# Will this change to a Trainium2 kernel pass its check?

The kernel runs 3 model parts in a row (tinystar, lstm, stablelm) on the 8 cores of one Trainium2 chip. It is written with Tile and Bass and kept as a source tree under src/, which a build step joins into one file. The check builds it, runs it in the instruction-level simulator with the race detector on, and compares the outputs with a reference. The source before the change passes.

## The change

~~~diff
--- a/src/common/norm.py
+++ b/src/common/norm.py
@@ -1,15 +1,21 @@
 from src.common.types import ALU, F32, P
 STATS, MOMENTS = 6, 2
-def normalize(core, out, x, width, eps, tag, chunk=384):
-    arena, nc = core.arena, core.nc
-    n = width // chunk
-    stats = arena.tile("small", [P, n, STATS], F32, at=0, name=f"{tag}_stats")
-    for i in range(n):
-        nc.vector.bn_stats(stats[:, i, :], x[:, i * chunk : (i + 1) * chunk])
-    moments = arena.tile("small", [P, MOMENTS], F32, at=128, name=f"{tag}_moments")
-    nc.vector.bn_aggr(moments[:], stats[:])
-    rstd = arena.tile("small", [P, 1], F32, at=160, name=f"{tag}_rstd")
-    nc.gpsimd.tensor_scalar(rstd[:], moments[:, 1:2], eps, None, ALU.add)
-    nc.gpsimd.tensor_tensor(rstd[:], rstd[:], core.half[:], ALU.pow)
-    nc.vector.tensor_scalar(out, x, moments[:, 0:1], rstd[:], ALU.subtract, ALU.mult)
+class Stats:
+    def __init__(self, core, x, width, tag, chunk=384):
+        self.core, self.x, self.chunk, self.tag, self.taken = core, x, chunk, tag, 0
+        self.tile = core.arena.tile("small", [P, width // chunk, STATS], F32, at=0, name=f"{tag}_stats")
+    def take(self):
+        i = self.taken
+        self.core.nc.vector.bn_stats(self.tile[:, i, :], self.x[:, i * self.chunk : (i + 1) * self.chunk])
+        self.taken += 1
+    def normalize(self, out, eps):
+        core, nc, arena = self.core, self.core.nc, self.core.arena
+        while self.taken < self.tile.shape[1]:
+            self.take()
+        moments = arena.tile("small", [P, MOMENTS], F32, at=128, name=f"{self.tag}_moments")
+        nc.vector.bn_aggr(moments[:], self.tile[:])
+        rstd = arena.tile("small", [P, 1], F32, at=160, name=f"{self.tag}_rstd")
+        nc.gpsimd.tensor_scalar(rstd[:], moments[:, 1:2], eps, None, ALU.add)
+        nc.gpsimd.tensor_tensor(rstd[:], rstd[:], core.half[:], ALU.pow)
+        nc.vector.tensor_scalar(out, self.x, moments[:, 0:1], rstd[:], ALU.subtract, ALU.mult)
 
--- a/src/common/vectors.py
+++ b/src/common/vectors.py
@@ -14,7 +14,7 @@
         view = self.rows[:].rearrange("n (p k) -> n k p", k=self.blocks)
         for k in range(self.blocks):
             core.nc.tensor.transpose(bank[:, k, :], view[:, k, :], core.consts.eye[0:n, 0:n])
-        core.nc.vector.tensor_copy(self.tile[:], bank[:])
+        core.nc.scalar.copy(self.tile[:], bank[:])
     def at(self, name, i, j):
         row = self.first[name] + i
         return self.tile[:, j, row : row + 1]
--- a/src/schedule.py
+++ b/src/schedule.py
@@ -36,17 +36,20 @@
             ])
         keys = Keys(core, "turn_keys")
         def idle(norm):
-            if norm == "m0":
+            if norm == "a0":
+                core.gains.turn("total")
+            elif norm == "m0":
                 first.extend(lstm_state.turn_state(core, *late[0], keys.role, "narrow"))
                 first.append(lstm_weights.turn_gate_biases(core, "up"))
+                core.stable_gains.turn("queries")
+                core.warm(4, "total")
             elif norm == "a1":
-                core.stable_gains.turn("total")
                 keys.turn_groups(1, "SS")
+                core.warm(3, "up_in")
             elif norm == "m1":
                 keys.turn_groups(1, "SS")
-        x, lstm_input = tinystar.run(core, x, load_rest, idle)
-        y0 = handover.round_output(core, x)
-        lstm_input.send_first(y0)
+                core.warm(5, "total")
+        y0, lstm_input = tinystar.run(core, x, load_rest, idle)
         keys.role = "late"
         core.nc.scalar.preload_act_table(ACT.Exp)
         core.stream.run_ahead(30)
--- a/src/stablelm/project.py
+++ b/src/stablelm/project.py
@@ -1,5 +1,5 @@
 from src.common.matmul import accumulate
-from src.common.norm import normalize
+from src.common.norm import Stats
 from src.common.types import ACT, ALU, BF16, F32, P, X
 from src.stablelm.config import BLOCKS, EPS, HEAD, HEADS, MINE, ROTARY, SEQS, UNIQUE
 def take_rows(core, rows):
@@ -10,7 +10,7 @@
     return x
 def normed(core, x):
     xn = core.arena.tile("sxn", [P, UNIQUE], BF16, name="sxn")
-    normalize(core, xn[:], x[:], UNIQUE, EPS, "s", chunk=512)
+    Stats(core, x[:], UNIQUE, "s", chunk=512).normalize(xn[:], EPS)
     return xn
 def turned(core, xn):
     arena, nc = core.arena, core.nc
--- a/src/tinystar/ffn.py
+++ b/src/tinystar/ffn.py
@@ -1,6 +1,6 @@
 from src.common.exchange import PairExchange
 from src.common.matmul import accumulate
-from src.common.types import ACT, ALU, BF16, F32, P
+from src.common.types import ACT, BF16, F32, P
 from src.tinystar.config import HIDDEN, KT, TOKENS, WIDTH
 from src.tinystar.output import HALVES
 from src.tinystar.weights import CHUNKS
@@ -8,8 +8,9 @@
 PER_BANK = 3
 def open_exchange(core, i):
     h = core.arena.tile("h_in", [P, KT, TOKENS], BF16, name=f"h_in{i}")
-    sums = core.arena.tile("partial_in", [P, WIDTH], F32, name=f"partial_in{i}")
-    return PairExchange(core, [h[:], sums[:]]), h, sums
+    sums = [core.arena.tile("sums_in", [P, WIDTH // 2], BF16, at=WIDTH * n, name=f"sums_in{i}{n}") for n in range(2)]
+    outs = [h, *sums]
+    return PairExchange(core, [out[:] for out in outs]), outs
 def up(core, i, h, weights, hid, role):
     nc = core.nc
     for group in range(BLOCKS // PER_BANK):
@@ -21,32 +22,35 @@
         for j in blocks:
             bias = core.gains.at("b_up", CHUNKS * i + j // KT, j % KT)
             nc.scalar.activation(hid[:, j, :], bank[:, j % PER_BANK, :], ACT.Gelu_apprx_tanh, bias=bias)
-def down(core, i, weights, hid, role, half, bias=False):
-    lo, hi = HALVES[half]
+def down(core, i, weights, hid, role, half, first=None, between=None):
+    nc, (lo, hi) = core.nc, HALVES[half]
     bank = core.arena.bank(role, [P, WIDTH // 2], F32, turn=half, name=f"{role}{i}_bank{half}")
     pairs = [(hid[:, k, :], weights[k // KT][:, k % KT, lo:hi]) for k in range(BLOCKS)]
-    if bias:
-        pairs.insert(0, (core.consts.ones[0:1, 0:TOKENS], core.rows.at("b_down", WIDTH * i + lo, hi - lo)))
-    accumulate(core.nc, bank[:], pairs)
+    if first:
+        pairs.insert(0, first)
+    accumulate(nc, bank[:], pairs[: BLOCKS // 2], stop=False)
+    if between:
+        between()
+    accumulate(nc, bank[:], pairs[BLOCKS // 2 :], start=False, stop=first is None)
     return bank
-def feed_forward(core, i, x, h, exchange, h_in, sums_in):
+def feed_forward(core, i, h, exchange, outs, finish, between=None):
     arena, nc = core.arena, core.nc
     core.stream.open(f"h{i}", exchange.send(h[:], 0))
     own, other = (arena.tile("hid", [P, BLOCKS, TOKENS], BF16, at=3072 * n, name=f"hid{i}{n}") for n in range(2))
     ups = [core.stream.get(f"up{i}{j}", ahead=0) for j in range(CHUNKS)]
     downs = [core.stream.get(f"down{i}{j}", ahead=0) for j in range(CHUNKS)]
-    core.stream.run_ahead(4)
+    core.stream.run_ahead(8)
     up(core, i, h, ups, own, "up")
-    up(core, i, h_in, ups, other, "up_in")
-    partial = arena.tile("partial", [P, WIDTH], F32, name=f"partial{i}")
+    up(core, i, outs[0], ups, other, "up_in")
     for half, copy in enumerate((nc.vector.tensor_copy, nc.scalar.copy)):
-        lo, hi = HALVES[half]
-        copy(partial[:, lo:hi], down(core, i, downs, other, "down_in", half)[:])
-    core.stream.open(f"sums{i}", exchange.send(partial[:], 1))
-    banks = [down(core, i, downs, own, "down", half, bias=True) for half in range(2)]
-    core.stream.run_ahead(4)
+        partial = arena.tile("partial", [P, WIDTH // 2], BF16, at=WIDTH * half, name=f"partial{i}{half}")
+        copy(partial[:], down(core, i, downs, other, "down_in", half)[:])
+        marks = exchange.send(partial[:], 1 + half)
+    core.stream.open(f"sums{i}", marks)
+    core.stream.run_ahead(8)
     for half, (lo, hi) in enumerate(HALVES):
-        nc.vector.tensor_tensor(x[:, lo:hi], x[:, lo:hi], banks[half][:], ALU.add)
-        if half == 0:
-            nc.vector.tensor_tensor(x[:], x[:], sums_in[:], ALU.add)
+        bias = core.consts.ones[0:1, 0:TOKENS], core.rows.at("b_down", WIDTH * i + lo, hi - lo)
+        bank = down(core, i, downs, own, "down", half, bias, between if half else None)
+        nc.tensor.matmul(bank[:], core.consts.eye[:], outs[1 + half][:], start=False, stop=True)
+        finish(half, bank)
 
--- a/src/tinystar/handover.py
+++ b/src/tinystar/handover.py
@@ -1,12 +1,29 @@
 from src.common.exchange import Exchange, store_on_first
-from src.common.types import BF16, P
+from src.common.types import ALU, BF16, P
 from src.tinystar.config import KT, TOKENS, WIDTH
+from src.tinystar.output import HALVES
 FIRST, STEP = 32, 12
 PARTS = [(0, 2), *((t, t + 1) for t in range(2, 8))]
-def round_output(core, x):
-    y0 = core.arena.tile("y0", [P, WIDTH], BF16, name="y0")
-    core.nc.vector.tensor_copy(y0[:], x[:])
-    return y0
+class End:
+    def __init__(self, core, x):
+        self.core, self.x = core, x
+        self.y0 = core.arena.tile("y0", [P, WIDTH], BF16, name="y0")
+        self.bank = None
+    def finish(self, half, bank):
+        lo, hi = HALVES[half]
+        self.core.nc.vector.tensor_tensor(self.y0[:, lo:hi], self.x[:, lo:hi], bank[:], ALU.add)
+        if half:
+            self.turn(range(KT // 2, KT))
+    def turn_first(self):
+        self.bank = self.core.arena.bank("narrow", [P, KT, TOKENS], BF16, turn=0, name="y0t_bank")
+        self.turn(range(KT // 2))
+    def turn(self, blocks):
+        for k in blocks:
+            self.core.nc.tensor.transpose(self.bank[:, k, :], self.y0[:, k * P : (k + 1) * P], self.core.consts.eye[:])
+    def send(self):
+        lstm_input = Input(self.core)
+        lstm_input.send_first(self.bank)
+        return self.y0, lstm_input
 class Input:
     def __init__(self, core):
         self.core, self.tiles, self.packed, at = core, [], [], 0
@@ -17,11 +34,8 @@
         self.exchange = Exchange(core, [self.out(0)])
     def out(self, part):
         return self.tiles[part][:].rearrange("p r k m -> p r (k m)")
-    def send_first(self, y0):
-        arena, nc, at = self.core.arena, self.core.nc, 0
-        bank = arena.bank("narrow", [P, KT, TOKENS], BF16, turn=0, name="y0t_bank")
-        for k in range(KT):
-            nc.tensor.transpose(bank[:, k, :], y0[:, k * P : (k + 1) * P], self.core.consts.eye[:])
+    def send_first(self, bank):
+        arena, nc = self.core.arena, self.core.nc
         lo, hi = FIRST, FIRST + STEP * PARTS[0][1]
         first = arena.tile("y0t", [P, KT, hi - lo], BF16, at=0, name="y0t_first")
         nc.vector.tensor_copy(first[:], bank[:, :, lo:hi])
--- a/src/tinystar/layer.py
+++ b/src/tinystar/layer.py
@@ -1,12 +1,14 @@
+from functools import partial
 from concourse import bass
-from src.common.types import BF16, F32, P
+from src.common.norm import Stats
+from src.common.types import ALU, BF16, F32, P
 from src.common.exchange import Exchange
 from src.tinystar.attend import Attention
 from src.tinystar.config import HEAD, HEADS, LAYERS, TOKENS, WIDTH
-from src.tinystar.handover import Input
+from src.tinystar.handover import End
 from src.tinystar.project import keys_and_values, normed, queries
 from src.tinystar.ffn import feed_forward, open_exchange
-from src.tinystar.output import attention_output
+from src.tinystar.output import HALVES, attention_output
 def load_tokens(core, ins):
     raw = core.arena.tile("x_first", [P, WIDTH], BF16, name="x_first")
     rows = ins["tinystar_x"].rearrange("(m c) d -> c m d", c=8)
@@ -26,17 +28,18 @@
 def run(core, x, load_rest, idle):
     raw, x = x, core.arena.tile("x", [P, WIDTH], F32, name="x")
     core.warm(26, "wide")
+    stats = Stats(core, raw[:], WIDTH, "a0")
     for i in range(LAYERS):
         every = core.arena.tile("kv_all", [P, 8, 2 * HEAD], BF16, name=f"kv_all{i}")
         exchange = Exchange(core, [every[:]])
-        before = None if i else lambda: core.gains.turn("total")
-        h = normed(core, x if i else raw, i, "g_a", "b_a", f"a{i}", before)
+        h = normed(core, stats, i, "g_a", "b_a", lambda: idle(f"a{i}"))
         if i == 0:
             core.nc.scalar.copy(x[:], raw[:])
             qt, kt = padded(core)
         keys_and_values(core, i, h, every, exchange)
-        exchange, h_in, sums_in = open_exchange(core, i)
-        core.warm(3, "turn_keys")
+        exchange, outs = open_exchange(core, i)
+        if i == 0:
+            core.warm(3, "turn_keys")
         queries(core, i, h, qt)
         attention = Attention(core, i, qt, kt)
         if i == 0:
@@ -45,12 +48,17 @@
             load_rest()
         attention.take(every)
         mix = attention.run()
-        attention_output(core, i, x, mix)
-        idle(f"m{i}")
-        h = normed(core, x, i, "g_m", "b_m", f"m{i}")
-        feed_forward(core, i, x, h, exchange, h_in, sums_in)
-        if i == LAYERS - 1:
-            lstm_input = Input(core)
-        idle(f"a{i + 1}")
-    return x, lstm_input
+        stats = Stats(core, x[:], WIDTH, f"m{i}")
+        attention_output(core, i, x, mix, stats)
+        h = normed(core, stats, i, "g_m", "b_m", lambda: idle(f"m{i}"))
+        if i < LAYERS - 1:
+            stats = Stats(core, x[:], WIDTH, f"a{i + 1}")
+            feed_forward(core, i, h, exchange, outs, partial(add, core, x, stats))
+    end = End(core, x)
+    feed_forward(core, i, h, exchange, outs, end.finish, end.turn_first)
+    return end.send()
+def add(core, x, stats, half, bank):
+    lo, hi = HALVES[half]
+    core.nc.vector.tensor_tensor(x[:, lo:hi], x[:, lo:hi], bank[:], ALU.add)
+    stats.take()
 
--- a/src/tinystar/output.py
+++ b/src/tinystar/output.py
@@ -2,12 +2,14 @@
 from src.common.types import ALU, F32, P
 from src.tinystar.config import PAIRS, TOKENS, WIDTH
 HALVES = columns(WIDTH, WIDTH // 2)
-def attention_output(core, i, x, mix):
+def attention_output(core, i, x, mix, stats):
     w, nc = core.stream.get(f"o{i}"), core.nc
-    core.warm(4, "total")
-    for turn, (lo, hi) in enumerate(HALVES):
-        bank = core.arena.bank("queries", [P, WIDTH // 2], F32, turn=turn, name=f"o{i}_bank{turn}")
-        pairs = [(mix[:, k, :], w[:, k, lo:hi]) for k in range(PAIRS)]
-        accumulate(nc, bank[:], pairs + [(core.consts.ones[0:1, 0:TOKENS], core.rows.at("b_o", WIDTH * i + lo, hi - lo))])
+    banks = [core.arena.bank("queries", [P, WIDTH // 2], F32, turn=n, name=f"o{i}_bank{n}") for n in range(2)]
+    for bank, (lo, hi) in zip(banks, HALVES):
+        nc.tensor.matmul(bank[:], core.consts.ones[0:1, 0:TOKENS], core.rows.at("b_o", WIDTH * i + lo, hi - lo), start=True, stop=False)
+    core.warm(3, "total")
+    for bank, (lo, hi) in zip(banks, HALVES):
+        accumulate(nc, bank[:], [(mix[:, k, :], w[:, k, lo:hi]) for k in range(PAIRS)], start=False)
         nc.vector.tensor_tensor(x[:, lo:hi], x[:, lo:hi], bank[:], ALU.add)
+        stats.take()
 
--- a/src/tinystar/plan.py
+++ b/src/tinystar/plan.py
@@ -13,7 +13,7 @@
     ("rows", 9728),
     ("wkv", 1536),
 ]
-IN_RING = [("h_in", 1536), ("partial", 3072), ("partial_in", 3072)]
+IN_RING = [("h_in", 1536), ("partial", 1536), ("sums_in", 1536)]
 SHARED = {"const_raw": "hid", "kv": "mixed", "x_first": "mix", "gains_rows": "x"}
 BANKS = {
     "wide": (0, 2, 2),
--- a/src/tinystar/project.py
+++ b/src/tinystar/project.py
@@ -1,16 +1,12 @@
 from src.common.matmul import accumulate
-from src.common.norm import normalize
 from src.common.transpose import turn_blocks
 from src.common.types import BF16, F32, P
 from src.tinystar.config import BLOCK_TOKENS, EPS, HEAD, KT, PAIRS, TOKENS, WIDTH
-def normed(core, x, i, gain, bias, tag, before=None):
-    arena = core.arena
+def normed(core, stats, i, gain, bias, before):
+    arena, tag = core.arena, stats.tag
     xn = arena.tile("xn", [P, WIDTH], BF16, name=f"{tag}_xn")
-    normalize(core, xn[:], x[:], WIDTH, EPS, tag)
-    if before:
-        before()
-    else:
-        core.warm(7, "total")
+    stats.normalize(xn[:], EPS)
+    before()
     h = arena.tile("h", [P, KT, TOKENS], BF16, name=f"{tag}_h")
     view = xn[:].rearrange("t (p k) -> t k p", k=KT)
     column = lambda name: lambda k: core.gains.at(name, i, k)
~~~

## Review

Nothing has been read yet beyond the change itself, which rewrites normalization, the feed-forward exchange and the handover. Which files make up src/, so that arena, exchange, stream and schedule code can be located?

~~~text
$ wc -l src/*
    1 src/NAME
  206 src/build.py
   24 src/common/arena.py
   47 src/common/consts.py
   24 src/common/core.py
   73 src/common/exchange.py
    7 src/common/matmul.py
   14 src/common/norm.py
    4 src/common/order.py
   21 src/common/pipe.py
   37 src/common/plan.py
    2 src/common/ring.py
   57 src/common/stream.py
   21 src/common/transpose.py
    9 src/common/types.py
   33 src/common/vectors.py
   41 src/late.py
   24 src/loads.py
    5 src/lstm/config.py
   51 src/lstm/layer.py
   37 src/lstm/output.py
   11 src/lstm/plan.py
   26 src/lstm/state.py
   47 src/lstm/step.py
   34 src/lstm/weights.py
   22 src/main.py
   55 src/schedule.py
   30 src/stablelm/cache.py
   12 src/stablelm/config.py
   61 src/stablelm/layer.py
   44 src/stablelm/mix.py
   20 src/stablelm/output.py
   38 src/stablelm/plan.py
   69 src/stablelm/project.py
   40 src/stablelm/scores.py
   52 src/stablelm/softmax.py
   23 src/stablelm/weights.py
  115 src/tinystar/attend.py
   14 src/tinystar/config.py
   51 src/tinystar/ffn.py
   46 src/tinystar/handover.py
   55 src/tinystar/layer.py
   12 src/tinystar/output.py
   28 src/tinystar/plan.py
   45 src/tinystar/project.py
   26 src/tinystar/weights.py
 1714 total
~~~

The listing shows 45 Python files and NAME, with arena, exchange, matmul, plan and stream in src/common. How does src/common/arena.py place a tile, and what do at= and turn= do when a second tile of the same role is requested?

~~~text
$ cat -n src/common/arena.py | sed -n '1,24p'
1	from src.common.plan import BANKS, BANK_BYTES, SPOTS
2	class Arena:
3	    def __init__(self, stack, tc):
4	        self.tc = tc
5	        self.sbuf = stack.enter_context(tc.sbuf_pool(name="arena", bufs=1))
6	        self.psum = stack.enter_context(tc.psum_pool(name="banks", bufs=1))
7	        self.count = 0
8	    def tile(self, spot, shape, dtype, at=0, name=None):
9	        first, size = SPOTS[spot]
10	        need = _free_bytes(shape, dtype)
11	        assert at + need <= size, f"{spot}: {at} + {need} bytes do not fit in {size}"
12	        self.count += 1
13	        return self.sbuf.tile(shape, dtype, name=name or f"{spot}_{self.count}", offset=first + at)
14	    def bank(self, role, shape, dtype, turn=0, name=None):
15	        first, width, slots = BANKS[role]
16	        assert _free_bytes(shape, dtype) <= width * BANK_BYTES, f"{role}: {shape} does not fit in {width} banks"
17	        self.count += 1
18	        bank = first + width * (turn % slots)
19	        return self.psum.tile(shape, dtype, name=name or f"{role}_{self.count}", offset=bank * BANK_BYTES)
20	def _free_bytes(shape, dtype):
21	    size = 4 if "32" in str(dtype) else 2
22	    for n in shape[1:]:
23	        size *= n
24	    return size
~~~

The listing shows src/tinystar/plan.py with 28 lines, where the change shrinks the ring entry partial to 1536 and replaces partial_in by sums_in of 1536. What sizes, sharing and PSUM banks does each tinystar role receive there?

~~~text
$ cat -n src/tinystar/plan.py | sed -n '1,28p'
1	WORK = [
2	    ("kt", 4096),
3	    ("vo", 2048),
4	    ("qt", 3072),
5	    ("x", 3072),
6	    ("xn", 1536),
7	    ("h", 1536),
8	    ("kv_all", 2048),
9	    ("pt", 3072),
10	    ("mix", 1536),
11	    ("mixed", 768),
12	    ("hid", 6144),
13	    ("rows", 9728),
14	    ("wkv", 1536),
15	]
16	IN_RING = [("h_in", 1536), ("partial", 3072), ("partial_in", 3072)]
17	SHARED = {"const_raw": "hid", "kv": "mixed", "x_first": "mix", "gains_rows": "x"}
18	BANKS = {
19	    "wide": (0, 2, 2),
20	    "queries": (0, 1, 2),
21	    "turn_keys": (2, 1, 2),
22	    "narrow": (4, 1, 3),
23	    "total": (7, 1, 1),
24	    "up": (4, 1, 4),
25	    "up_in": (0, 1, 4),
26	    "down_in": (4, 1, 2),
27	    "down": (6, 1, 2),
28	}
~~~

The listing shows src/schedule.py with 55 lines, where the change adds gains.turn under a0, moves stable_gains.turn from a1 to m0 and leaves keys.turn_groups under a1 and m1. In which order does the schedule call layers, idle slots and the late loads?

~~~text
$ cat -n src/schedule.py | sed -n '1,55p'
1	from contextlib import ExitStack
2	from src.common.core import Core
3	from src.common.types import ACT
4	from src.common.stream import Stream
5	from src.common.vectors import Columns, Rows
6	from src.loads import bulk
7	from src.late import late_layers
8	from src.lstm.layer import Lstm
9	from src.lstm import state as lstm_state
10	from src.lstm import weights as lstm_weights
11	from src.stablelm import weights as stablelm_weights
12	from src.stablelm.cache import Keys
13	from src.tinystar import handover
14	from src.tinystar import layer as tinystar
15	from src.tinystar import weights as tinystar_weights
16	def run(tc, ins, outs):
17	    with ExitStack() as stack:
18	        core = Core(stack, tc)
19	        stack.enter_context(tc.manual_schedule())
20	        x = tinystar.load_tokens(core, ins)
21	        core.stream = Stream(core, bulk(core, ins))
22	        core.stream.start("q0")
23	        core.load_consts()
24	        core.consts.load("eye")
25	        core.gains = Columns(core, "gains", 6, tinystar_weights.column_vectors(ins), core.nc.scalar)
26	        core.consts.cast("eye")
27	        core.rows = Rows(core, "rows", tinystar_weights.row_vectors(ins), core.nc.scalar)
28	        core.consts.load("step", "spread", "split")
29	        late, first = [], []
30	        def load_rest():
31	            core.stable_gains = Columns(core, "stable_gains", 8, stablelm_weights.column_vectors(ins), core.nc.gpsimd)
32	            rows = lstm_weights.row_vectors(ins, core.pid) + stablelm_weights.row_vectors(ins)
33	            core.rows_late = Rows(core, "rows_late", rows, core.nc.gpsimd)
34	            late.extend([
35	                lstm_state.load_state(core, ins), lstm_weights.load_output_bias(core, ins), stablelm_weights.load_angles(core, ins)
36	            ])
37	        keys = Keys(core, "turn_keys")
38	        def idle(norm):
39	            if norm == "m0":
40	                first.extend(lstm_state.turn_state(core, *late[0], keys.role, "narrow"))
41	                first.append(lstm_weights.turn_gate_biases(core, "up"))
42	            elif norm == "a1":
43	                core.stable_gains.turn("total")
44	                keys.turn_groups(1, "SS")
45	            elif norm == "m1":
46	                keys.turn_groups(1, "SS")
47	        x, lstm_input = tinystar.run(core, x, load_rest, idle)
48	        y0 = handover.round_output(core, x)
49	        lstm_input.send_first(y0)
50	        keys.role = "late"
51	        core.nc.scalar.preload_act_table(ACT.Exp)
52	        core.stream.run_ahead(30)
53	        keys.turn_groups(3)
54	        core.warm(6, "rows")
55	        late_layers(core, Lstm(core, *first, late[1], lstm_input), keys, late[2], y0, outs)
~~~

The listing shows src/common/plan.py with 37 lines next to the arena. How are the role lists turned into SBUF offsets and what is checked there?

~~~text
$ cat -n src/common/plan.py | sed -n '1,37p'
1	from src.common.ring import SLOT, SLOTS
2	from src.lstm import plan as lstm
3	from src.stablelm import plan as stablelm
4	from src.tinystar import plan as tinystar
5	SBUF_BYTES = 192 * 1024
6	BANK_BYTES = 2048
7	SPOTS = {}
8	BANKS = tinystar.BANKS | lstm.BANKS | stablelm.BANKS
9	def lay(first, table, limit=SBUF_BYTES):
10	    for name, size in table:
11	        assert name not in SPOTS and first % 32 == 0, name
12	        SPOTS[name] = (first, size)
13	        first += size
14	    assert first <= limit, f"{table[-1][0]} ends at {first}, {first - limit} bytes too far"
15	    return first
16	RING = lay(0, [
17	    ("fixed", 32),
18	    ("consts", 2688),
19	    ("gains", 384),
20	    ("stable_gains", 128),
21	    ("angles", 32),
22	    ("rows_late", 2560),
23	    ("small", 1024),
24	    *lstm.FIXED,
25	    *stablelm.FIXED,
26	])
27	KEYS = lay(RING, [("ring", SLOT * (SLOTS + 1))])
28	WORK = lay(KEYS, [("keys", 65536)])
29	lay(RING + SLOT * SLOTS, tinystar.IN_RING, KEYS)
30	lay(WORK, tinystar.WORK)
31	lay(WORK, lstm.WORK + stablelm.WORK)
32	GAP = RING + stablelm.GAP
33	lay(GAP, stablelm.EARLY, GAP + stablelm.GAP_BYTES)
34	lay(GAP, stablelm.LATE, GAP + stablelm.GAP_BYTES)
35	for table in (tinystar.SHARED, stablelm.SHARED):
36	    for spot, owner in table.items():
37	        SPOTS[spot] = SPOTS[owner]
~~~

src/common/plan.py shows tinystar.WORK and lstm.WORK + stablelm.WORK both laid from WORK, while tinystar.IN_RING starts SLOT * SLOTS bytes into the ring. The change allocates y0 before the last feed_forward. Where does src/stablelm/plan.py place its spots, and is y0 among them?

~~~text
$ cat -n src/stablelm/plan.py | sed -n '1,38p'
1	FIXED = [("stable_gains_rows", 2048)]
2	WORK = [
3	    ("y0", 1536),
4	    ("values", 8192),
5	    ("sx", 2048),
6	    ("query_blocks", 2048),
7	    ("v_new", 512),
8	    ("scores", 2048),
9	    ("top", 256),
10	    ("spread_max", 512),
11	]
12	SHARED = {"weight_sums": "smix_all", "y2_mine": "v_new", "smix": "spread_max"}
13	WEIGHTS = {"sk": 0, "sv": 8192, "so": 16384, "sq": 64512}
14	GAP, GAP_BYTES = 24576, 20480
15	EARLY = [
16	    ("sxn", 2048),
17	    ("sh", 4096),
18	    ("qk", 1024),
19	    ("turning", 1024),
20	    ("product", 1024),
21	    ("angles_cast", 64),
22	]
23	LATE = [
24	    ("shifted", 2048),
25	    ("weight_blocks", 4096),
26	    ("new_diagonal", 1024),
27	    ("srec", 2048),
28	    ("smix_half", 2048),
29	    ("smix_all", 4096),
30	    ("y2", 4096),
31	]
32	BANKS = {"late": (5, 1, 2), "qk": (7, 1, 1), "odd": (4, 1, 1)}
33	def values_spot(group):
34	    if group < 2:
35	        return "values", 4096 * group
36	    if group < 4:
37	        return "ring", WEIGHTS["sq"] + 4096 * (group - 2)
38	    return ("ring", 4096 * (group - 4)) if group < 8 else ("keys", 4096 * (group - 8))
~~~

src/tinystar/plan.py shows bank 7 shared by total and the second down bank, and bank 4 by narrow, up and down_in. Where does src/lstm/plan.py place its FIXED and WORK spots and banks, including any y0 entry?

~~~text
$ cat -n src/lstm/plan.py | sed -n '1,11p'
1	FIXED = [("state", 3072), ("cell", 768), ("state_mine", 384), ("h0", 2048), ("c0", 256), ("lstm_b_o", 256), ("gate_bias", 32)]
2	WORK = [
3	    ("xt", 9216),
4	    ("x_mine", 1536),
5	    ("step", 3456),
6	    ("y1_mine", 2048),
7	    ("y1", 4096),
8	    ("y0t", 1408),
9	]
10	WEIGHTS = {"w_in": 46080, "w_back": 54272, "lstm_o": 62464}
11	BANKS = {"gates": (0, 1, 3), "rows": (3, 1, 1)}
~~~

The plans place y0 at WORK + 21760 to 23296 (lstm.WORK sums 9216+1536+3456+2048+4096+1408), while hid starts at WORK + 22784, so 512 bytes overlap, and End allocates y0 before feed_forward allocates hid. What do the docs say of overlapping tiles, explicit offsets and release order?

~~~text
$ grep -rnE 'overlap|offset=|release|deadlock' docs
(library or docs, not printed)
~~~

Line 29 of docs/trainium-docs/programming-models/02-tile.md refers to a section on tile offsets. What orders an earlier tile's writes against a later overlapping tile there?

~~~text
$ cat -n docs/trainium-docs/programming-models/02-tile.md | sed -n '26,100p'
(library or docs, not printed)
~~~

Both hid placement and y0 placement are known; the order of their accesses is still open. In the old src/tinystar/ffn.py, what is the first write of hid and in which order do up and down touch it?

~~~text
$ cat -n src/tinystar/ffn.py | sed -n '1,51p'
1	from src.common.exchange import PairExchange
2	from src.common.matmul import accumulate
3	from src.common.types import ACT, ALU, BF16, F32, P
4	from src.tinystar.config import HIDDEN, KT, TOKENS, WIDTH
5	from src.tinystar.output import HALVES
6	from src.tinystar.weights import CHUNKS
7	BLOCKS = HIDDEN // P
8	PER_BANK = 3
9	def open_exchange(core, i):
10	    h = core.arena.tile("h_in", [P, KT, TOKENS], BF16, name=f"h_in{i}")
11	    sums = core.arena.tile("partial_in", [P, WIDTH], F32, name=f"partial_in{i}")
12	    return PairExchange(core, [h[:], sums[:]]), h, sums
13	def up(core, i, h, weights, hid, role):
14	    nc = core.nc
15	    for group in range(BLOCKS // PER_BANK):
16	        bank = core.arena.bank(role, [P, PER_BANK, TOKENS], F32, turn=group, name=f"{role}{i}_bank{group}")
17	        blocks = range(PER_BANK * group, PER_BANK * (group + 1))
18	        for j in blocks:
19	            columns = weights[j // KT][:].rearrange("p k (q j) -> p k j q", j=KT)[:, :, j % KT, :]
20	            accumulate(nc, bank[:, j % PER_BANK, :], [(columns[:, k, :], h[:, k, :]) for k in range(KT)])
21	        for j in blocks:
22	            bias = core.gains.at("b_up", CHUNKS * i + j // KT, j % KT)
23	            nc.scalar.activation(hid[:, j, :], bank[:, j % PER_BANK, :], ACT.Gelu_apprx_tanh, bias=bias)
24	def down(core, i, weights, hid, role, half, bias=False):
25	    lo, hi = HALVES[half]
26	    bank = core.arena.bank(role, [P, WIDTH // 2], F32, turn=half, name=f"{role}{i}_bank{half}")
27	    pairs = [(hid[:, k, :], weights[k // KT][:, k % KT, lo:hi]) for k in range(BLOCKS)]
28	    if bias:
29	        pairs.insert(0, (core.consts.ones[0:1, 0:TOKENS], core.rows.at("b_down", WIDTH * i + lo, hi - lo)))
30	    accumulate(core.nc, bank[:], pairs)
31	    return bank
32	def feed_forward(core, i, x, h, exchange, h_in, sums_in):
33	    arena, nc = core.arena, core.nc
34	    core.stream.open(f"h{i}", exchange.send(h[:], 0))
35	    own, other = (arena.tile("hid", [P, BLOCKS, TOKENS], BF16, at=3072 * n, name=f"hid{i}{n}") for n in range(2))
36	    ups = [core.stream.get(f"up{i}{j}", ahead=0) for j in range(CHUNKS)]
37	    downs = [core.stream.get(f"down{i}{j}", ahead=0) for j in range(CHUNKS)]
38	    core.stream.run_ahead(4)
39	    up(core, i, h, ups, own, "up")
40	    up(core, i, h_in, ups, other, "up_in")
41	    partial = arena.tile("partial", [P, WIDTH], F32, name=f"partial{i}")
42	    for half, copy in enumerate((nc.vector.tensor_copy, nc.scalar.copy)):
43	        lo, hi = HALVES[half]
44	        copy(partial[:, lo:hi], down(core, i, downs, other, "down_in", half)[:])
45	    core.stream.open(f"sums{i}", exchange.send(partial[:], 1))
46	    banks = [down(core, i, downs, own, "down", half, bias=True) for half in range(2)]
47	    core.stream.run_ahead(4)
48	    for half, (lo, hi) in enumerate(HALVES):
49	        nc.vector.tensor_tensor(x[:, lo:hi], x[:, lo:hi], banks[half][:], ALU.add)
50	        if half == 0:
51	            nc.vector.tensor_tensor(x[:], x[:], sums_in[:], ALU.add)
~~~

For tiles placed with offset=, 02-tile.md line 48 has a first write wait for the last use of the tiles already written on those bytes; hid10 is such a tile for y0. Does the documentation of manual_schedule keep each engine in program order, so that PE could not move past a waiting transpose?

~~~text
$ grep -rnE 'manual_schedule|Deadlock detected' docs/trainium-docs/programming-models/02-tile.md
(library or docs, not printed)
~~~

src/tinystar/ffn.py shows hid written by scalar activations at line 23 and read by accumulate at line 30, which src/common/matmul.py defines. On which engine and in which order does accumulate issue its pairs, and do its start and stop arguments fit the split accumulation?

~~~text
$ cat -n src/common/matmul.py | sed -n '1,7p'
1	def accumulate(nc, out, pairs, start=True, stop=True):
2	    last = len(pairs) - 1
3	    for i, (lhsT, rhs) in enumerate(pairs):
4	        product = nc.tensor.matmul(out, lhsT, rhs, start=start and i == 0, stop=stop and i == last)
5	    return product
6	def columns(width, step):
7	    return [(lo, min(lo + step, width)) for lo in range(0, width, step)]
~~~

02-tile.md line 184 has manual_schedule without engines= keep the written order on each engine, and matmul.py puts accumulate on nc.tensor with fitting start and stop. Does the check report the cycle around y0?

## Verdict

1. The change moves the first write of y0 from after the last feed_forward into End.finish(0), and its first transposes (turn_first) into the middle of the second down accumulation.
2. Place: y0 starts at WORK + 9216+1536+3456+2048+4096+1408 = 21760 and ends at 21760+1536 = 23296 (src/lstm/plan.py 2-9, src/stablelm/plan.py 3). hid starts at WORK + 4096+2048+3072+3072+1536+1536+2048+3072+1536+768 = 22784 (src/tinystar/plan.py 2-12). hid10 is own at offset 0, so 512 bytes overlap.
3. Before, round_output wrote y0 when the hid reads were already issued, so the wait could be met.
4. Now hid10 is written by the scalar activations in up, before y0. 02-tile.md line 48 makes the first write of y0 wait for the last use of hid10, although columns 0 to 383 do not touch the shared bytes. That last use is the second part of down, half 1, on the tensor engine.
5. schedule.py line 19 keeps written order: those matmuls stand behind turn_first, whose transposes read y0. The write waits for the matmuls, the matmuls for the transposes, the transposes for the write: a cycle.
6. Split accumulation is closed by matmul.py 1-5. Open, weighed lower: the sums gate taking only the second send's mark, bank 7 shared by total and down, BF16 rounding of the partial sums.

Forecast: deadlock.

## The check

~~~text
tile_stack_tinystar_lstm_stablelm.py: 44 modules, 1586 lines
E   concourse.bass_interp.DeadlockException: Deadlock detected!
E   Tile y0_1957 (needed by I-2592, InstTensorTensor from src/tinystar/handover.py:14) is waiting for a slot of tag 'offset=176736 bytes=1536 bufs=1 align_bytes=32' of pool 'arena' (bufs=1); live tiles on the bytes of that tag's free slots: hid10_2089.
E   If tiles on the same bytes must be live at the same time, give one of them other bytes, for example with offset= or a larger ring window.
Core 0 deadlocked waiting for tile slot y0_1957 (space=SB, bytes=196608, tag=Some("offset=176736 bytes=1536 bufs=1 align_bytes=32_arena_95")) in I-2592
(cores stuck: [0]; every core's waits and its program are in check.log)
1 failed
~~~

## Finding the cause

The output answers that the build stops on y0_1957, needed by I-2592 of src/tinystar/handover.py:14, while hid10_2089 is live on its bytes. Which waits and source lines does check.log print for y0, hid10 and the stuck tensor-engine queue?

~~~text
$ grep -rnE 'y0_|hid10|I-2592|handover|ffn.py' check.log
3:Core 0, ins I-2601, InstMatmult from src/tinystar/handover.py:22 deadlocked waiting for instruction I-2592, InstTensorTensor from src/tinystar/handover.py:14 to complete in instruction I-2601
4:Core 0, ins I-2602, InstMatmult from src/tinystar/handover.py:22 deadlocked waiting for instruction I-2592, InstTensorTensor from src/tinystar/handover.py:14 to complete in instruction I-2602
5:Core 0, ins I-2602, InstMatmult from src/tinystar/handover.py:22 deadlocked waiting for instruction I-2601, InstMatmult from src/tinystar/handover.py:22 to start in instruction I-2602
6:Core 0, ins I-2603, InstMatmult from src/tinystar/handover.py:22 deadlocked waiting for instruction I-2592, InstTensorTensor from src/tinystar/handover.py:14 to complete in instruction I-2603
7:Core 0, ins I-2603, InstMatmult from src/tinystar/handover.py:22 deadlocked waiting for instruction I-2602, InstMatmult from src/tinystar/handover.py:22 to start in instruction I-2603
8:Core 0, ins I-2603, InstMatmult from src/tinystar/handover.py:22 deadlocked waiting for instruction I-2601, InstMatmult from src/tinystar/handover.py:22 to start in instruction I-2603
9:Core 0, ins I-2604, InstMatmult from src/common/matmul.py:4 deadlocked waiting for instruction I-2603, InstMatmult from src/tinystar/handover.py:22 to start in instruction I-2604
16:Core 0, ins I-2611, InstMatmult from src/tinystar/ffn.py:54 deadlocked waiting for instruction I-2610, InstMatmult from src/common/matmul.py:4 to start in instruction I-2611
17:Core 0, ins I-2612, InstTensorTensor from src/tinystar/handover.py:14 deadlocked waiting for instruction I-2611, InstMatmult from src/tinystar/ffn.py:54 to complete in instruction I-2612
18:Core 0, ins I-2612, InstTensorTensor from src/tinystar/handover.py:14 deadlocked waiting for instruction I-2592, InstTensorTensor from src/tinystar/handover.py:14 to start in instruction I-2612
19:Core 0, ins I-2613, InstMatmult from src/tinystar/handover.py:22 deadlocked waiting for instruction I-2612, InstTensorTensor from src/tinystar/handover.py:14 to complete in instruction I-2613
20:Core 0, ins I-2613, InstMatmult from src/tinystar/handover.py:22 deadlocked waiting for instruction I-2611, InstMatmult from src/tinystar/ffn.py:54 to start in instruction I-2613
21:Core 0, ins I-2613, InstMatmult from src/tinystar/handover.py:22 deadlocked waiting for instruction I-2602, InstMatmult from src/tinystar/handover.py:22 to start in instruction I-2613
22:Core 0, ins I-2613, InstMatmult from src/tinystar/handover.py:22 deadlocked waiting for instruction I-2601, InstMatmult from src/tinystar/handover.py:22 to start in instruction I-2613
23:Core 0, ins I-2613, InstMatmult from src/tinystar/handover.py:22 deadlocked waiting for instruction I-2603, InstMatmult from src/tinystar/handover.py:22 to start in instruction I-2613
[cut]
~~~

The output names y0 at offset 176736 in pool arena, matching WORK + 21760. Which lines of src/ name y0, y0t, lstm.WORK or stablelm.WORK, so that moving y0 disturbs no other reader?

~~~text
$ grep -rnE 'y0|\.WORK|import plan' src
src/tinystar/handover.py:10:        self.y0 = core.arena.tile("y0", [P, WIDTH], BF16, name="y0")
src/tinystar/handover.py:14:        self.core.nc.vector.tensor_tensor(self.y0[:, lo:hi], self.x[:, lo:hi], bank[:], ALU.add)
src/tinystar/handover.py:18:        self.bank = self.core.arena.bank("narrow", [P, KT, TOKENS], BF16, turn=0, name="y0t_bank")
src/tinystar/handover.py:22:            self.core.nc.tensor.transpose(self.bank[:, k, :], self.y0[:, k * P : (k + 1) * P], self.core.consts.eye[:])
src/tinystar/handover.py:26:        return self.y0, lstm_input
src/tinystar/handover.py:40:        first = arena.tile("y0t", [P, KT, hi - lo], BF16, at=0, name="y0t_first")
src/tinystar/handover.py:44:        rest = arena.tile("y0t", [P, len(PARTS) - 1, KT, STEP], BF16, at=512, name="y0t_rest")
src/tinystar/handover.py:54:def send_output(core, y0):
src/tinystar/handover.py:55:    rows = core.nc.dram_tensor("y0_first", [8 * P, WIDTH], BF16)
src/tinystar/handover.py:57:    Exchange(core, firsts=[(rows[:, :], lambda rank: slots[rank])]).send_to_first({0: y0[:]})
src/schedule.py:52:        y0, lstm_input = tinystar.run(core, x, load_rest, idle)
src/schedule.py:58:        late_layers(core, Lstm(core, *first, late[1], lstm_input), keys, late[2], y0, outs)
src/common/plan.py:2:from src.lstm import plan as lstm
src/common/plan.py:3:from src.stablelm import plan as stablelm
src/common/plan.py:4:from src.tinystar import plan as tinystar
src/common/plan.py:30:lay(WORK, tinystar.WORK)
src/common/plan.py:31:lay(WORK, lstm.WORK + stablelm.WORK)
src/lstm/plan.py:8:    ("y0t", 1408),
src/late.py:7:def late_layers(core, lstm, keys, angles, y0, outs):
src/late.py:31:            kept = handover.send_output(core, y0)
src/stablelm/plan.py:3:    ("y0", 1536),
~~~

check.log shows I-2601 to I-2603 (handover.py:22) waiting for I-2592, and I-2604 (matmul.py:4) for I-2603 to start; the grep shows y0 in stablelm.WORK and handover.py:40 and 44 placing y0t. Does y0 on bytes whose owners are already finished pass?

The message names y0_1957, whose first write is I-2592 (End.finish, handover.py:14), and hid10_2089, live on its bytes. y0 spans WORK + 21760 to 23296 and hid starts at WORK + 22784, so Tile makes I-2592 wait for the last use of hid10, in the second part of the own matmuls of down for half 1. That part follows turn_first on the tensor engine: I-2604 (matmul.py:4) cannot start before I-2603, and the transposes I-2601 to I-2603 (handover.py:22) wait for I-2592. The change set this off by writing and transposing y0 while down still reads hid; the old round_output wrote y0 after all of them were issued. Exchanging the places of y0 and y0t puts y0 at 20352 to 21888, under pt and mix, and leaves the later spots unmoved.

~~~diff
--- a/src/lstm/plan.py
+++ b/src/lstm/plan.py
@@ -5,6 +5,7 @@
     ("step", 3456),
     ("y1_mine", 2048),
     ("y1", 4096),
+    ("y0", 1536),
     ("y0t", 1408),
 ]
 WEIGHTS = {"w_in": 46080, "w_back": 54272, "lstm_o": 62464}
--- a/src/stablelm/plan.py
+++ b/src/stablelm/plan.py
@@ -1,6 +1,5 @@
 FIXED = [("stable_gains_rows", 2048)]
 WORK = [
-    ("y0", 1536),
     ("values", 8192),
     ("sx", 2048),
     ("query_blocks", 2048),
~~~

The build likely orders every instruction now, since pt and mix have their last uses in attention and its output, ahead of finish, and y0t, which then lies over mix, mixed and hid, is first written after the down matmuls. The check likely passes.

~~~text
tile_stack_tinystar_lstm_stablelm.py: 44 modules, 1586 lines
Relative error of output 0 in the simulator: 4.582e-03
Relative error of output 1 in the simulator: 4.905e-03
Relative error of output 2 in the simulator: 5.959e-03
1 passed
~~~

The fix was run again with one part left out at a time (lines of the changed kernel):
- src/lstm/plan.py:8: needed; without it: E   KeyError: 'y0'
- src/stablelm/plan.py:3: needed; without it: E   AssertionError: y0

## Why

y0 (WORK + 21760 to 23296) and hid10 (from WORK + 22784) shared 512 bytes. For tiles placed with offset=, as in src/common/arena.py:13, 02-tile.md makes a first write wait for the last use of tiles already written on its bytes. So I-2592 (src/tinystar/handover.py:14), the first write of y0, waited for hid10; transposes I-2601 to I-2603 waited for I-2592, and the down matmul I-2604 (src/common/matmul.py:4), which reads hid10, waited for I-2603 to start. The patch kept this order and put y0 on bytes clear of hid; the check passed. The leave-one-out runs failed on spot names and do not test this.

In these runs, transposing y0 ahead of hid10's last matmuls failed while the two tiles shared bytes and held when they did not; with shared bytes, writing y0 after those matmuls held.

Read before the verdict: src/common/arena.py:1-24, src/tinystar/plan.py:1-28, src/schedule.py:1-55, src/common/plan.py:1-37, src/stablelm/plan.py:1-38, src/lstm/plan.py:1-11, docs/trainium-docs/programming-models/02-tile.md:26-100, src/tinystar/ffn.py:1-51, src/common/matmul.py:1-7.
